# Will this change to a Trainium2 kernel pass its check?

The kernel runs 3 model parts in a row (gemma1b, dsv2, olmo1) on the 8 cores of one Trainium2 chip. It is written with Tile and Bass and kept as a source tree under src/, which a build step joins into one file. The check builds it, runs it in the instruction-level simulator with the race detector on, and compares the outputs with a reference. The source before the change passes.

## The change

~~~diff
--- a/src/gemma1b/turn_x.py
+++ b/src/gemma1b/turn_x.py
@@ -16,13 +16,16 @@
     e = ts(k.dve, out, src, gain, ALU.mult) if kt in SHARE else activate(k, out, src, ACT.Copy, scale=gain)
     k.banks.free[b] = e
     k.m.setdefault("xT", []).append(e)
+def _rest(n):
+    return range(4 * n, min(4 * n + 4, KT))
 def turn_rest(k, n, bank):
-    tiles_ = range(4 * n, min(4 * n + 4, KT))
     k.pe.wait(k.m["x"][2], k.banks.free[bank])
-    for kt in tiles_:
-        t = turn(k, k.banks.turn(bank, 128, 128, 128 * (kt - 4 * n)), k.sb["x_tok"][:, 2, bass.ds(kt, 128, step=KT)], k.c["ident"], mark=kt == tiles_[-1])
-    k.act.wait(t, k.m["g_a"])
-    for kt in tiles_:
+    for kt in _rest(n):
+        k.m["rest", n] = turn(k, k.banks.turn(bank, 128, 128, 128 * (kt - 4 * n)), k.sb["x_tok"][:, 2, bass.ds(kt, 128, step=KT)],
+                              k.c["ident"], mark=kt == _rest(n)[-1])
+def evict_rest(k, n, bank):
+    k.act.wait(k.m["rest", n], k.m["g_a"])
+    for kt in _rest(n):
         src, gain = k.banks.turn(bank, 128, 128, 128 * (kt - 4 * n)), k.g["g_a"][:, kt : kt + 1]
         e = activate(k, k.sb["xT"][:, kt, 256:384], src, ACT.Copy, scale=gain)
     k.banks.free[bank] = e
--- a/src/phases/attention.py
+++ b/src/phases/attention.py
@@ -13,9 +13,9 @@
     inputs.load_tables(k)
     act_tables.use(k, "exp")
     consts.fill(k)
+    inputs.load_own(k)
     inputs.pad(k)
     consts.load_gains(k)
-    inputs.load_own(k)
     consts.load_rotation(k)
     d_inputs.load_small(k)
     consts.load_tables(k)
@@ -27,9 +27,8 @@
     for k0 in (0, 3, 6):
         inputs.load_up(k, "w_gate", 0, k0, k0 + 3)
     inputs.load_x48(k)
-    for k0 in (0, 3, 6):
+    for k0 in (0, 3):
         inputs.load_up(k, "w_up", 0, k0, k0 + 3)
-    inputs.load_up(k, "w_gate", 1, 0, 9)
 def turn_and_project_keys(k):
     warm(k, 8, 5)
     consts.first_gain(k)
@@ -59,35 +58,43 @@
     qkv.project(k, "q", 0)
     qkv.scales(k, "q", 0)
     tables.build_queries(k, 1, 0)
+    turn_x.token_scales(k, 0, 2)
+    warm(k, 2, 6)
     qkv.turn_rotated(k, "k", 0, 0)
+    warm(k, 2, 6)
+    qkv.rotate(k, "q", 0, 0)
     qkv.turn_rotated(k, "k", 1, 1)
-    qkv.rotate(k, "q", 0, 0)
+    qkv.project(k, "v", 0)
+    qkv.values(k, 0)
     turn_x.token_squares(k, 2)
-    turn_x.token_scales(k, 0, 3)
+    qkv.turn_rotated(k, "q", 0, 0)
     turn_x.turn_rest(k, 0, 6)
-    qkv.project(k, "v", 0)
-    qkv.turn_rotated(k, "q", 0, 0)
-    qkv.values(k, 0)
     turn_x.turn_rest(k, 1, 4)
     attend.scores(k, 0, 2)
     attend.softmax(k, 0, 2)
     qkv.project(k, "v", 1)
-    turn_x.turn_rest(k, 2, 6)
     qkv.values(k, 1)
+    turn_x.evict_rest(k, 0, 6)
+    turn_x.evict_rest(k, 1, 4)
+    warm(k, 4, 1)
+    attend.turn_probs(k, 0, 5)
+    turn_x.turn_rest(k, 2, 3)
+    turn_x.evict_rest(k, 2, 3)
+    warm(k, 2, 1)
+    attend.mix(k, 0, 7)
     turn_x.token_ew(k, 2, 3)
-    qkv.project(k, "k", 2)
-    attend.turn_probs(k, 0, 5)
-    qkv.scales(k, "k", 2)
-    attend.mix(k, 0, 7)
-    qkv.project(k, "q", 1)
     out.partial(k, 0, ((0, 0, 3, False), (2, 3, 2, True), (3, 5, 2, False), (5, 7, 2, True)))
 def second_queries(k):
+    qkv.project(k, "k", 2)
+    qkv.scales(k, "k", 2)
+    turn_x.own_ew(k, 1, 7)
     qkv.rotate(k, "k", 2, 1)
-    turn_x.own_ew(k, 1, 7)
+    qkv.project(k, "q", 1)
     tables.build_queries(k, 1, 1)
     qkv.scales(k, "q", 1)
     qkv.rotate(k, "q", 1, 0)
     qkv.project(k, "v", 2)
+    turn_x.token_scales(k, 2, 3)
     qkv.turn_rotated(k, "k", 2, 1)
     qkv.values(k, 2)
     consts.turn_gains(k, 5)
@@ -108,8 +115,9 @@
     first_loads(k)
     turn_and_project_keys(k)
     first_queries(k)
-    inputs.load_up(k, "w_up", 1, 0, 9, k.m["w parts", 0].ready)
-    d_inputs.load_kv(k)
+    inputs.load_up(k, "w_up", 0, 6, 9, k.m["w parts", 0].ready)
+    for name in ("w_gate", "w_up"):
+        inputs.load_up(k, name, 1, 0, 9)
     second_queries(k)
     residual(k)
     act_tables.use(k, "gelu")
--- a/src/phases/mlp.py
+++ b/src/phases/mlp.py
@@ -4,7 +4,8 @@
 from src.gemma1b import attend, finish, inputs, mlp, out
 UP = ((0, 2), (1, 3))
 def stream_for_dsv2(k):
-    inputs.load_down(k, 0, 3, k.m["hT", 1].ready)
+    d_inputs.load_kv(k, k.m["hT", 0])
+    inputs.load_down(k, 0, 3)
     inputs.load_down(k, 3, 7)
     d_inputs.load_tiles(k, "w_q", 0, 16, [k.m["head scale", "q", 1], k.m["xo"]])
     d_inputs.load_tiles(k, "w_lift", 0, 4)
@@ -28,7 +29,7 @@
         up(g, j)
         for step in last_group(k, n):
             step()
-        for i in {2: (0,), 3: (1,), 4: (2, 3), 5: (4, 5), 6: (6,), 7: (7,), 8: (8,)}.get(n, ()):
+        for i in {7: (0, 1), 8: (2, 3), 9: (4,), 10: (5, 6), 11: (7,), 12: (8,)}.get(n, ()):
             fold.fold_tile(k, "wkv", i)
     act_tables.use(k, "exp")
     d_inputs.pad(k, [k.m["x1", 2], k.m["y_attn", 1]])
~~~

## Review

The diff reorders first_queries, second_queries and the weight loads in src/phases/attention.py, and splits turn_rest into a turn and an evict_rest. This read asks in what order the phase functions stand around those hunks, and which banks each turn_rest call names.

~~~text
$ cat -n src/phases/attention.py | sed -n '1,80p'
1	from src.common import act_tables, consts
2	from src.common.warm import warm
3	from src.dsv2 import inputs as d_inputs
4	from src.gemma1b import attend, inputs, out, qkv, tables, turn_x
5	def first_loads(k):
6	    k.read_core_index()
7	    consts.load_ident(k)
8	    inputs.load_x(k, 0)
9	    consts.load_gain(k)
10	    inputs.load_x(k, 1)
11	    inputs.load_head_gains(k)
12	    inputs.load_keys(k)
13	    inputs.load_tables(k)
14	    act_tables.use(k, "exp")
15	    consts.fill(k)
16	    inputs.pad(k)
17	    consts.load_gains(k)
18	    inputs.load_own(k)
19	    consts.load_rotation(k)
20	    d_inputs.load_small(k)
21	    consts.load_tables(k)
22	    k.exchange.prime()
23	    inputs.load_qkv(k, "w_q", k.m["x"][1])
24	    inputs.load_qkv(k, "w_v")
25	    inputs.load_last_x(k)
26	    inputs.load_out(k)
27	    for k0 in (0, 3, 6):
28	        inputs.load_up(k, "w_gate", 0, k0, k0 + 3)
29	    inputs.load_x48(k)
30	    for k0 in (0, 3, 6):
31	        inputs.load_up(k, "w_up", 0, k0, k0 + 3)
32	    inputs.load_up(k, "w_gate", 1, 0, 9)
33	def turn_and_project_keys(k):
34	    warm(k, 8, 5)
35	    consts.first_gain(k)
36	    turn_x.pick(k)
37	    turn_x.token_squares(k, 0)
38	    for kt in range(9):
39	        turn_x.turn_tile(k, kt)
40	        if kt > 2:
41	            qkv.keys(k, kt - 3)
42	        if kt == 2:
43	            turn_x.token_squares(k, 1)
44	            warm(k, 4, 5)
45	        if kt == 4:
46	            tables.spread_gains(k, 1)
47	        if kt > 4:
48	            tables.build_keys(k, 1, kt - 5)
49	    for kt in range(6, 9):
50	        qkv.keys(k, kt)
51	def first_queries(k):
52	    turn_x.token_ew(k, 0, 2)
53	    turn_x.own_ew(k, 0, 7)
54	    warm(k, 4, 5)
55	    qkv.scales(k, "k", 0)
56	    qkv.rotate(k, "k", 0, 0)
57	    qkv.scales(k, "k", 1)
58	    qkv.rotate(k, "k", 1, 1)
59	    qkv.project(k, "q", 0)
60	    qkv.scales(k, "q", 0)
61	    tables.build_queries(k, 1, 0)
62	    qkv.turn_rotated(k, "k", 0, 0)
63	    qkv.turn_rotated(k, "k", 1, 1)
64	    qkv.rotate(k, "q", 0, 0)
65	    turn_x.token_squares(k, 2)
66	    turn_x.token_scales(k, 0, 3)
67	    turn_x.turn_rest(k, 0, 6)
68	    qkv.project(k, "v", 0)
69	    qkv.turn_rotated(k, "q", 0, 0)
70	    qkv.values(k, 0)
71	    turn_x.turn_rest(k, 1, 4)
72	    attend.scores(k, 0, 2)
73	    attend.softmax(k, 0, 2)
74	    qkv.project(k, "v", 1)
75	    turn_x.turn_rest(k, 2, 6)
76	    qkv.values(k, 1)
77	    turn_x.token_ew(k, 2, 3)
78	    qkv.project(k, "k", 2)
79	    attend.turn_probs(k, 0, 5)
80	    qkv.scales(k, "k", 2)
~~~

The lines show the old order of calls to line 80: turn_rest used banks 6, 4, 6, and the change makes them 6, 4, 3 with evictions delayed. They do not show what the callees wait on. This read opens turn_x.py, named by the diff, and asks what token_squares, token_scales, token_ew, own_ew and turn_rest wait on and which banks and marks each one sets.

~~~text
$ cat -n src/gemma1b/turn_x.py | sed -n '1,75p'
1	import concourse.bass as bass
2	from src.common.kit import ACT, ALU, F32
3	from src.common.ops import activate, copy, mm, rsqrt, ts, turn
4	from src.gemma1b.config import EPS, KT, OWN
5	SHARE = (0, 2, 4, 6, 8)
6	TURN = (0, 7, 6)
7	def turn_tile(k, kt):
8	    b = TURN[kt % 3]
9	    k.pe.wait(k.m["ident"], k.banks.free[b])
10	    for i in range(2):
11	        k.pe.wait(k.m["x"][i])
12	        t = turn(k, k.banks.turn(b, 128, 128, 128 * i), k.sb["x_tok"][:, i, bass.ds(kt, 128, step=KT)], k.c["ident"], mark=i == 1)
13	    out, src, gain = k.sb["xT"][:, kt, 0:256], k.banks.turn(b, 128, 256), k.g["g_a"][:, kt : kt + 1]
14	    lane = k.dve if kt in SHARE else k.act
15	    lane.wait(t, k.m["g_a"])
16	    e = ts(k.dve, out, src, gain, ALU.mult) if kt in SHARE else activate(k, out, src, ACT.Copy, scale=gain)
17	    k.banks.free[b] = e
18	    k.m.setdefault("xT", []).append(e)
19	def turn_rest(k, n, bank):
20	    tiles_ = range(4 * n, min(4 * n + 4, KT))
21	    k.pe.wait(k.m["x"][2], k.banks.free[bank])
22	    for kt in tiles_:
23	        t = turn(k, k.banks.turn(bank, 128, 128, 128 * (kt - 4 * n)), k.sb["x_tok"][:, 2, bass.ds(kt, 128, step=KT)], k.c["ident"], mark=kt == tiles_[-1])
24	    k.act.wait(t, k.m["g_a"])
25	    for kt in tiles_:
26	        src, gain = k.banks.turn(bank, 128, 128, 128 * (kt - 4 * n)), k.g["g_a"][:, kt : kt + 1]
27	        e = activate(k, k.sb["xT"][:, kt, 256:384], src, ACT.Copy, scale=gain)
28	    k.banks.free[bank] = e
29	    k.m.setdefault("xT rest", []).append(e)
30	def pick(k):
31	    k.m["pick"] = copy(k.dve, k.sb.tiny("pick", [128, 64], F32)[:], k.c["ident"][:, bass.ds(k.dve_pid % 2, 64, step=2)])
32	def token_squares(k, i):
33	    sb = k.sb
34	    if i == 0:
35	        sb.tiny("x_ssq", [128, 3], F32)
36	    k.act.wait(k.m["x"][i])
37	    k.m["x_ssq", i] = activate(k, sb["junk"][:, i, :], sb["x_tok"][:, i, :], ACT.Square, accum=sb["x_ssq"][:, i : i + 1])
38	def token_ew(k, i0, i1):
39	    sb, c = k.sb, slice(i0, i1)
40	    if i0 == 0:
41	        for n in ("x_w", "x_r", "x_ew"):
42	            sb.tiny(n, [128, 3], F32)
43	    k.dve.wait([k.m["x_ssq", i] for i in range(i0, i1)])
44	    a = ts(k.dve, sb["x_w"][:, c], sb["x_ssq"][:, c], 1.0 / 1152, ALU.mult, EPS, ALU.add)
45	    k.dve.wait(a)
46	    b = ts(k.dve, sb["x_ew"][:, c], sb["x_w"][:, c], EPS, ALU.mult)
47	    for i in range(i0, i1):
48	        k.m["ew", i] = b
49	def token_scales(k, i0, i1):
50	    sb, r = k.sb, k.sb["x_r"][:, i0:i1]
51	    k.act.wait([k.m["x_ssq", i] for i in range(i0, i1)], k.m["eps"])
52	    e = rsqrt(k, r, r, sb["x_ssq"][:, i0:i1], 1.0 / 1152, sb["eps"][:])
53	    for i in range(i0, i1):
54	        k.m["r", i] = e
55	def own_ew(k, i, bank):
56	    sb, n = k.sb, 64 * (2 - i)
57	    if i == 0:
58	        sb.tiny("q_ew", [128, 2], F32)
59	    out = k.banks.acc(bank, n, 1)
60	    for part, j in enumerate((0, 1) if i == 0 else (2,)):
61	        k.pe.wait(k.m["ew", j], k.m["pick"], k.banks.free[bank])
62	        t = mm(k, out[64 * part : 64 * part + 64, :], sb["pick"][:], sb["x_ew"][:, j : j + 1], True, True, mark=True)
63	    k.dve.wait(t)
64	    k.m["q ew", i] = k.banks.free[bank] = copy(k.dve, sb["q_ew"][0:n, i : i + 1], out)
65	def own_x(k, bank):
66	    k.pe.wait(k.m["x48"], k.banks.free[bank])
67	    for kt in range(KT):
68	        t = turn(k, k.banks.turn(bank, 128, OWN, OWN * kt), k.sb["x48"][:, 128 * kt : 128 * kt + 128], k.c["ident"][0:48, 0:48], mark=kt == KT - 1)
69	    k.dve.wait(t)
70	    k.m["xo"] = k.banks.free[bank] = copy(k.dve, k.sb["xo"][:], k.banks.turn(bank, 128, 432).rearrange("p (k t) -> p k t", k=KT))
~~~

turn_rest sets free[bank] only at line 28, so banks 6 and 4 keep an old mark between the new turn_rest and evict_rest; token_scales sets r per tile. These lines do not show who else takes those banks. This read opens qkv.py and asks which banks and marks project, values, turn_rotated, scales and rotate use.

~~~text
$ cat -n src/gemma1b/qkv.py | sed -n '1,80p'
1	import concourse.bass as bass
2	from src.common.kit import ACT, ALU, F32
3	from src.common.ops import activate, copy, mm, rsqrt, stt, tt, turn
4	from src.gemma1b.config import KT
5	BANK = {("k", 0): 2, ("k", 1): 3, ("k", 2): 4, ("q", 0): 5, ("q", 1): 6, ("v", 0): 7, ("v", 1): 0, ("v", 2): 1}
6	def _mm(k, what, i, kt):
7	    w, n = k.sb[f"w_{what}"][:, kt, :], _rows(what, i)
8	    if what == "q":
9	        x = k.sb["xT"][:, kt, bass.ds(k.pe_parity + 256 * i, n, step=2)]
10	    else:
11	        x = k.sb["xT"][:, kt, 128 * i : 128 * i + 128]
12	    return mm(k, k.banks.acc(BANK[what, i], n, 256), x, w, kt == 0, kt == KT - 1, mark=kt == KT - 1)
13	def keys(k, kt):
14	    k.pe.wait(k.m["xT"][kt], k.m["w_k"], [k.banks.free[BANK["k", i]] for i in range(2)])
15	    for i in range(2):
16	        k.m["proj", "k", i] = _mm(k, "k", i, kt)
17	def project(k, what, i):
18	    late = i == 2 or (what, i) == ("q", 1)
19	    k.pe.wait(k.m["xT rest" if late else "xT"], k.m[f"w_{what}"], k.banks.free[BANK[what, i]])
20	    for kt in range(KT):
21	        k.m["proj", what, i] = _mm(k, what, i, kt)
22	def values(k, i):
23	    bank = BANK["v", i]
24	    k.act.wait(k.m["proj", "v", i], k.m["r", i])
25	    e = activate(k, k.sb["v"][:, i, :], k.banks.acc(bank, 128, 256), ACT.Copy, scale=k.sb["x_r"][:, i : i + 1])
26	    k.banks.free[bank] = e
27	    k.m.setdefault("v", []).append(e)
28	def _rows(what, i):
29	    return 64 if (what, i) == ("q", 1) else 128
30	def _scale(k, what, i):
31	    n, at = _rows(what, i), i + 3 * (what == "q")
32	    return k.sb["h_ssq"][0:n, at : at + 1], k.sb["h_rr"][0:n, at : at + 1]
33	def scales(k, what, i):
34	    sb, n = k.sb, _rows(what, i)
35	    if "h_ssq" not in sb.tensors:
36	        sb.tiny("h_ssq", [128, 5], F32), sb.tiny("h_rr", [128, 5], F32)
37	    src, (ssq, rr) = k.banks.acc(BANK[what, i], n, 256), _scale(k, what, i)
38	    k.act.wait(k.m["proj", what, i], k.m.get("junk"))
39	    a = k.m["junk"] = activate(k, sb["junk"][0:n, 0, 0:256], src, ACT.Square, accum=ssq)
40	    ew, ew_ready = (sb["x_ew"], k.m["ew", i]) if what == "k" else (sb["q_ew"], k.m["q ew", i])
41	    k.act.wait(a, ew_ready)
42	    k.m["head scale", what, i] = rsqrt(k, rr, rr, ssq, 1.0 / 256, ew[0:n, i : i + 1])
43	def rotate(k, what, i, slot):
44	    sb, dve, pool, n = k.sb, k.dve, k.pool, _rows(what, i)
45	    src, (_, rr) = k.banks.acc(BANK[what, i], n, 256), _scale(k, what, i)
46	    dve.wait(k.m["head scale", what, i], k.m["table", what] if what == "k" else k.m["table", what, i], k.m.get(("t free", slot)))
47	    c, s = "c" + what, "s" + what
48	    t1, t2, kr = sb["t1"][0:n, slot, :], sb["t2"][0:n, slot, :], sb["kr"][0:n, slot, :]
49	    stt(dve, t1, src, rr, sb[c][0:n, i, :], ALU.mult, ALU.mult)
50	    a = stt(dve, t2, src, rr, sb[s][0:n, i, :], ALU.mult, ALU.mult)
51	    k.banks.free[BANK[what, i]] = a
52	    pool.wait(a, k.m.get(("kr free", slot)))
53	    tt(pool, kr[:, 0:128], t1[:, 0:128], t2[:, 128:256], ALU.subtract)
54	    k.m["t free", slot] = k.m["kr", what, i] = tt(pool, kr[:, 128:256], t1[:, 128:256], t2[:, 0:128], ALU.add)
55	def turn_rotated(k, what, i, slot):
56	    sb, n, bank = k.sb, _rows(what, i), BANK[what, i]
57	    k.pe.wait(k.m["kr", what, i], k.banks.free[bank])
58	    for half in (0, 1):
59	        t = turn(k, k.banks.turn(bank, 128, n, n * half), sb["kr"][0:n, slot, 128 * half : 128 * half + 128], k.c["ident"][0:n, 0:n], mark=half == 1)
60	    k.m["kr free", slot] = t
61	    k.dve.wait(t)
62	    e = copy(k.dve, sb[f"{what}T"][:, :, 128 * i : 128 * i + n], k.banks.turn(bank, 128, 2 * n).rearrange("p (h t) -> p h t", h=2))
63	    k.banks.free[bank] = e
64	    k.m.setdefault(f"{what}T", []).append(e)
~~~

In qkv.py the BANK table gives v1 bank 0, v2 bank 1, q1 bank 6, q0 bank 5, and rotate waits kr free and t free by slot. Unanswered: what the added warm calls do to banks 6 and 1, which build_queries and project also name. This read opens warm.py, imported at attention.py line 2, and asks whether warm waits for and marks its bank.

~~~text
$ cat -n src/common/warm.py | sed -n '1,20p'
1	from src.common.ops import mm
2	def warm(k, n, bank):
3	    k.pe.wait(k.m["ones"], k.banks.free[bank])
4	    ones = k.sb["ones"][:]
5	    for _ in range(n):
6	        t = mm(k, k.banks.acc(bank, 128, 512), ones, ones.unsqueeze(1).to_broadcast([128, 4, 128]), True, True, mark=_ == n - 1)
7	    k.banks.free[bank] = t
~~~

build_queries is called with bank 1 at attention.py line 61, and two of the added warm calls name bank 1 after it. This read opens tables.py, imported at attention.py line 4, and asks which engine last reads bank 1 there and where its free mark is set.

~~~text
$ cat -n src/gemma1b/tables.py | sed -n '1,45p'
1	from src.common.kit import ALU
2	from src.common.ops import mm, tt
3	def spread_gains(k, bank):
4	    k.pe.wait(k.m["g_n"], k.m["ones"], k.banks.free[bank])
5	    k.m["head gains"] = mm(k, k.banks.acc(bank, 128, 512), k.sb["ones"][0:1, :], k.sb["head_gains"][0:1, :], True, True, mark=True)
6	def _build(k, bank, first, names, sources, rows, tiles, parts):
7	    gains = k.banks.acc(bank, 128, 256, first)
8	    for part in parts:
9	        i, half = divmod(part, 2)
10	        out, x = k.sb[names[i]][rows, tiles, 128 * half : 128 * half + 128], k.sb[sources[i]][rows, tiles, :]
11	        g = gains[rows, 128 * half : 128 * half + 128].unsqueeze(1).to_broadcast(list(x.shape))
12	        e = tt(k.dve, out, x, g, ALU.mult)
13	    k.banks.free[bank] = e
14	    return e
15	def build_keys(k, bank, part):
16	    k.dve.wait(k.m["head gains"], k.m["cos"])
17	    k.m["table", "k"] = _build(k, bank, 0, ("ck", "sk"), ("cos", "sin"), slice(0, 128), slice(0, 3), [part])
18	def build_queries(k, bank, i):
19	    k.dve.wait(k.m["head gains"], k.m["own"])
20	    k.m["table", "q", i] = _build(k, bank, 256, ("cq", "sq"), ("cos_q", "sin_q"), slice(0, (128, 64)[i]), slice(i, i + 1), range(4))
~~~

warm.py line 6 writes 512 columns of its bank; spread_gains keeps head gains in bank 1, and build_queries reads columns from 256 there, waiting only for head gains and own. Hazards: that overwrite; unfinished banks 6 and 4; load order and memory of w_gate, w_up, wkv; evictions blocking act. Which overflow guard and banks does attend.py, called in the hunk, hold?

~~~text
$ cat -n src/gemma1b/attend.py | sed -n '1,75p'
1	from src.common.ops import act_copy, copy, mm, turn
2	from src.common.softmax import row_softmax
3	from src.gemma1b.config import SCALE
4	ROWS = (128, 64)
5	BLOCKS = (2, 3)
6	def scores(k, a, bank):
7	    sb, n, keys = k.sb, ROWS[a], 128 * BLOCKS[a]
8	    k.pe.wait(k.m["kT"][0 : BLOCKS[a]], k.m["qT"][a], k.m["own"], k.banks.free[bank])
9	    s = k.banks.acc(bank, n, keys)
10	    mm(k, s, k.c["ident"][0:n, 0:n], sb["mask"][0:n, a, 0:keys], True, False)
11	    for half in (0, 1):
12	        t = mm(k, s, sb["qT"][:, half, 128 * a : 128 * a + n], sb["kT"][:, half, 0:keys], False, half == 1, mark=half == 1)
13	    k.m["scores", a] = (s, t, sb["prob"][0:n, a, 0:keys], sb["probn"][0:n, a, 0:keys])
14	def softmax(k, a, bank):
15	    (k.m["prob", a],), (k.banks.free[bank],) = row_softmax(k, f"g{a}", [k.m["scores", a]], SCALE)
16	def turn_probs(k, a, bank):
17	    sb, n, blocks = k.sb, ROWS[a], BLOCKS[a]
18	    k.pe.wait(k.m["prob", a], k.banks.free[bank])
19	    for i in range(blocks):
20	        t = turn(k, k.banks.turn(bank, 128, n, n * i), sb["probn"][0:n, a, 128 * i : 128 * i + 128], k.c["ident"][0:n, 0:n], mark=i == blocks - 1)
21	    out, src = sb["probT"][:, 0:blocks, 128 * a : 128 * a + n], k.banks.turn(bank, 128, blocks * n).rearrange("p (i t) -> p i t", i=blocks)
22	    lane = (k.dve, k.act)[a]
23	    lane.wait(t)
24	    k.m["probT", a] = k.banks.free[bank] = copy(lane, out, src) if a == 0 else act_copy(k, out, src)
25	def mix(k, a, bank):
26	    sb, n, blocks = k.sb, ROWS[a], BLOCKS[a]
27	    k.pe.wait(k.m["probT", a], k.m["v"][0:blocks], k.banks.free[bank])
28	    for half in (0, 1):
29	        for i in range(blocks):
30	            t = mm(k, k.banks.acc(bank, 128, n, n * half), sb["v"][:, i, 128 * half : 128 * half + 128],
31	                   sb["probT"][:, i, 128 * a : 128 * a + n], i == 0, i == blocks - 1, mark=i == blocks - 1)
32	    out = sb["mixT"][:, :, 128 * a : 128 * a + n]
33	    if a:
34	        k.act.wait(t)
35	        k.m["mixT", a] = k.banks.free[bank] = act_copy(k, out, k.banks.acc(bank, 128, 2 * n).rearrange("p (h t) -> p h t", h=2))
36	    else:
37	        k.dve.wait(t)
38	        for half in (0, 1):
39	            src = k.banks.acc(bank, 128, n, n * half).rearrange("p (g s t) -> p g s t", g=2, s=8)
40	            k.m["mixT", a] = k.banks.free[bank] = copy(k.dve, out[:, half].rearrange("p (s g t) -> p g s t", s=8, g=2), src)
~~~

attend.py takes each bank as an argument; the diff gives scores and softmax bank 2 in the gap, and turn_probs and mix banks 5 and 7 after it, so banks 6 and 4 stay unshared there. attend.py shows no overflow guard and hands the scores to row_softmax. This grep asks where softmax, acc, ones and head gains stand in src, and where the load, memory and fold functions of the diff's other hunks are defined.

~~~text
$ grep -rnE 'def (row_softmax|acc|turn|load_up|load_down|load_kv|load_own|load_x48|pad|fold_tile|load_tiles|fill|tiny|partial|mm)\b|reduce_max|ALU\.max|negate|"head_gains"|\["ones"\]|"w parts"|psum_tensor|alloc_psum' src
src/olmo1/attend.py:23:    a = tt(dve, top[:], top[:], new, ALU.max)
src/gemma1b/inputs.py:33:def load_x48(k):
src/gemma1b/inputs.py:38:def load_up(k, name, part, k0, k1, after=()):
src/gemma1b/inputs.py:42:def load_down(k, k0, k1, after=()):
src/gemma1b/inputs.py:48:def pad(k):
src/gemma1b/inputs.py:54:        batch.load(k.sb["head_gains"][0:1, 256 * i : 256 * i + 256], k.ins[f"gemma1b_{name}"].rearrange("(a c) -> a c", a=1))
src/gemma1b/inputs.py:56:def load_own(k):
src/gemma1b/tables.py:4:    k.pe.wait(k.m["g_n"], k.m["ones"], k.banks.free[bank])
src/gemma1b/tables.py:5:    k.m["head gains"] = mm(k, k.banks.acc(bank, 128, 512), k.sb["ones"][0:1, :], k.sb["head_gains"][0:1, :], True, True, mark=True)
src/gemma1b/plan.py:11:    at = row("D", 0, ("mask", [128, 2, 384], BF), ("cos", [128, 3, 128], BF), ("sin", [128, 3, 128], BF), ("head_gains", [1, 512], BF),
src/gemma1b/finish.py:22:    ones = [sb["twos"][:] if kt < 7 else sb["ones"][:] for kt in range(KT)]
src/gemma1b/out.py:6:def partial(k, a, places):
src/gemma1b/out.py:23:    k.m["w parts", a] = k.exchange.scatter(flat("w_dst"), flat("w_src"), "R p S f -> S p R f", after=parts)
src/gemma1b/out.py:25:    k.pe.wait(k.m["w parts", a], k.banks.free[bank])
src/phases/attention.py:111:    inputs.load_up(k, "w_up", 1, 0, 9, k.m["w parts", 0].ready)
src/common/warm.py:3:    k.pe.wait(k.m["ones"], k.banks.free[bank])
src/common/warm.py:4:    ones = k.sb["ones"][:]
src/common/arena.py:20:    def tiny(self, name, shape, dtype):
src/common/banks.py:4:        self.f32 = [nc.alloc_psum_tensor(f"bank{b}", [128, 512], mybir.dt.float32) for b in range(8)]
src/common/banks.py:7:    def acc(self, b, n, cols, first=0):
src/common/banks.py:9:    def turn(self, b, n, cols, first=0):
src/common/consts.py:47:def fill(k):
src/common/ops.py:2:def mm(k, out, lhsT, rhs, start, stop, mark=False):
src/common/ops.py:5:def turn(k, out, in_, ident, mark=False):
src/common/ops.py:28:    return k.dve.done(k.nc.vector.reduce_max(out=out, in_=a, axis=X))
src/common/softmax.py:3:def row_softmax(k, name, parts, scale):
src/common/norms.py:20:    sums, t = column_sums(k, bank, pieces, ones or k.sb["ones"][:], [ready, k.m["ones"]])
src/common/norms.py:27:    k.pe.wait(ready, k.m["ones"], k.banks.free[bank])
src/common/norms.py:29:        t = mm(k, out, sq[:, i, :], k.sb["ones"][:, 0:1], i == 0, i == sq.shape[1] - 1, mark=i == sq.shape[1] - 1)
src/dsv2/inputs.py:11:def load_kv(k, after=()):
src/dsv2/inputs.py:15:def load_tiles(k, name, k0, k1, after=()):
src/dsv2/inputs.py:18:def load_up(k, name, k0, k1, after):
src/dsv2/inputs.py:21:def pad(k, after):
src/dsv2/inputs.py:29:def load_down(k, hidden, after):
src/dsv2/fold.py:9:def fold_tile(k, what, j):
src/dsv2/out.py:29:    k.pe.wait(k.m["x2_sq", g], k.m["ones"], k.banks.free[bank])
src/dsv2/out.py:31:        t = mm(k, k.banks.acc(bank, 128, 1), sb["x2_sq"][:, m, _cols(g)], sb["ones"][:, 0:1], m == 0, m == 1, mark=m == 1)
~~~

The grep shows banks.py line 4 allocating eight fixed PSUM tensors, row_softmax in softmax.py, reduce_max in ops.py, and loads in two inputs.py files. Overwritten bank 1 gains would scale query scores, so overflow decides between wrong values and NaN. This read asks whether row_softmax subtracts a row maximum before the exponent.

~~~text
$ cat -n src/common/softmax.py | sed -n '1,40p'
1	from src.common.kit import ACT, ALU, F32
2	from src.common.ops import activate, rowmax, ts
3	def row_softmax(k, name, parts, scale):
4	    top, total = k.sb.tiny(f"{name}_top", [128, len(parts)], F32), k.sb.tiny(f"{name}_sum", [128, len(parts)], F32)
5	    column = lambda t, i, s: t[0 : s.shape[0], i : i + 1]
6	    maxima = []
7	    for i, (s, ready, _, _) in enumerate(parts):
8	        k.dve.wait(ready)
9	        maxima.append(rowmax(k, column(top, i, s), s))
10	    for i, (s, _, _, _) in enumerate(parts):
11	        k.dve.wait(maxima[i])
12	        maxima[i] = ts(k.dve, column(top, i, s), column(top, i, s), -scale, ALU.mult)
13	    reads = []
14	    for i, (s, _, e, _) in enumerate(parts):
15	        k.act.wait(maxima[i])
16	        reads.append(activate(k, e, s, ACT.Exp, scale=scale, bias=column(top, i, s), accum=column(total, i, s)))
17	    done = []
18	    for i, (s, _, e, p) in enumerate(parts):
19	        k.dve.wait(reads[i])
20	        a = k.dve.done(k.nc.vector.reciprocal(column(total, i, s), column(total, i, s)))
21	        k.dve.wait(a)
22	        done.append(ts(k.dve, p, e, column(total, i, s), ALU.mult))
23	    return done, reads
~~~

Yes: softmax.py lines 9, 12 and 16 subtract the row maximum, so larger scores need not overflow. Still open are the moved loads of load_own, load_up and load_kv. This read opens src/gemma1b/inputs.py, to which the grep pointed, and asks which queue each load takes, what it waits on and whether pad writes where load_own loads.

~~~text
$ cat -n src/gemma1b/inputs.py | sed -n '1,75p'
1	import numpy as np
2	import concourse.bass as bass
3	from src.common.consts import NEVER, Batch, inline
4	from src.common.stream import tiles
5	from src.gemma1b.config import FF, GROUPS, HIDDEN, KT, PAD, PARTS, WINDOW
6	def masks():
7	    out = []
8	    for p in (0, 1):
9	        gap = np.arange(p, 384, 2)[:, None] - np.arange(384)[None, :]
10	        out.append(np.where((gap >= 0) & (gap < WINDOW), 0.0, NEVER))
11	    return np.stack(out, axis=1)
12	def load_x(k, *tiles_):
13	    x = k.ins["gemma1b_x"].rearrange("(i p) d -> p i d", p=128)
14	    for i in tiles_:
15	        batch = Batch(k, k.act, f"x{i}")
16	        batch.load(k.sb["x_tok"][:, i, :], x[:, i, :])
17	        k.m.setdefault("x", []).append(batch.mark())
18	def load_last_x(k):
19	    k.m["x"].append(k.stream.load(k.sb["x_tok"][:, 2, :], k.ins["gemma1b_x"][256:384, :]))
20	def _by_row(k, name):
21	    return k.sb[name][:], k.ins[f"gemma1b_{name}"].rearrange("(p k) c -> p k c", k=KT)
22	def load_keys(k):
23	    batch = Batch(k, k.act, "w_k")
24	    batch.load(*_by_row(k, "w_k"))
25	    k.m["w_k"] = batch.mark()
26	def load_qkv(k, name, after=()):
27	    k.m[name] = k.stream.load(*_by_row(k, name), after)
28	def load_tables(k):
29	    batch = Batch(k, k.act, "cos")
30	    for name in ("cos", "sin"):
31	        batch.load(k.sb[name][:], k.ins[f"gemma1b_{name}"].rearrange("(i p) d -> p i d", p=128))
32	    k.m["cos"] = batch.mark()
33	def load_x48(k):
34	    x, x48 = k.ins["gemma1b_x"], k.sb["x48"]
35	    k.m["x48"] = [k.stream.load(x48[16 * g : 16 * g + 16, :], x[bass.ds(k.sp_pid * 16 + 128 * g, 16), :]) for g in range(GROUPS)]
36	def load_out(k):
37	    k.m["w_o"] = k.stream.load(k.sb["w_o"][:], tiles(k.ins["gemma1b_w_o"], 0, 2))
38	def load_up(k, name, part, k0, k1, after=()):
39	    c0, c1 = PARTS[part]
40	    out = k.sb[name][:, FF * k0 : FF * k1].rearrange("p (k c) -> p k c", c=FF)[:, :, c0:c1]
41	    k.m.setdefault((name, part), []).append(k.stream.load(out, tiles(k.ins[f"gemma1b_{name}"], k0, k1)[:, :, c0:c1], after))
42	def load_down(k, k0, k1, after=()):
43	    down, n, full = k.ins["gemma1b_w_down"], HIDDEN[-1][1], min(k1, 6)
44	    if k0 < full:
45	        k.m.setdefault("w_down", []).append(k.stream.load(k.sb["w_down"][:, k0:full, :], tiles(down, k0, full), after))
46	    if k1 == 7:
47	        k.m.setdefault("w_down", []).append(k.stream.load(k.sb["w_down"][0:n, 6, :], down[768:864, :], after))
48	def pad(k):
49	    for name in ("w_gate", "w_up"):
50	        k.m["pad"] = k.pool.done(k.nc.gpsimd.memset(k.sb[name][:, KT * FF : KT * FF + PAD], 0.0))
51	def load_head_gains(k):
52	    batch = Batch(k, k.act, "gemma_gains")
53	    for i, name in enumerate(("g_kn", "g_qn")):
54	        batch.load(k.sb["head_gains"][0:1, 256 * i : 256 * i + 256], k.ins[f"gemma1b_{name}"].rearrange("(a c) -> a c", a=1))
55	    k.m["g_n"] = batch.mark()
56	def load_own(k):
57	    sb, c = k.sb, Batch(k, k.pool, "gemma_own")
58	    own, mask = bass.ds(k.pool_pid % 2, 1), inline(k, "gemma_mask", masks())
59	    for name in ("cos", "sin"):
60	        src, t = k.ins[f"gemma1b_{name}"].rearrange("(i two) d -> i two d", two=2), sb[f"{name}_q"]
61	        c.load(t[:, 0:1, :], src[0:128, own, :])
62	        c.load(t[0:64, 1:2, :], src[128:192, own, :])
63	    c.load(sb["mask"][:, 0:1, 0:256], mask[0:128, own, 0:256])
64	    c.load(sb["mask"][0:64, 1:2, :], mask[128:192, own, :])
65	    k.m["own"] = c.mark()
~~~

inputs.py shows load_up and load_down on k.stream, load_own filling its own tables and pad only columns past KT*FF of w_gate and w_up. It does not show memory placement. load_down lost hT 1, while load_kv gained hT 0. This read opens mlp.py from the diff and asks when fold_tile consumes wkv.

~~~text
$ cat -n src/phases/mlp.py | sed -n '1,60p'
1	from src.common import act_tables
2	from src.dsv2 import fold
3	from src.dsv2 import inputs as d_inputs
4	from src.gemma1b import attend, finish, inputs, mlp, out
5	UP = ((0, 2), (1, 3))
6	def stream_for_dsv2(k):
7	    inputs.load_down(k, 0, 3, k.m["hT", 1].ready)
8	    inputs.load_down(k, 3, 7)
9	    d_inputs.load_tiles(k, "w_q", 0, 16, [k.m["head scale", "q", 1], k.m["xo"]])
10	    d_inputs.load_tiles(k, "w_lift", 0, 4)
11	    d_inputs.load_tiles(k, "w_o", 0, 16)
12	def gemma1b_down(k, g, banks=(0, 1, 2)):
13	    for c in range(3):
14	        mlp.down_part(k, g, c, banks[c], c == 1)
15	def last_group(k, n):
16	    return {
17	        0: [lambda: attend.turn_probs(k, 1, 4), lambda: attend.mix(k, 1, 5)],
18	        1: [lambda: out.partial(k, 1, ((6, 0, 5, False), (7, 5, 4, True))), lambda: fold.turn_tables(k, 4)],
19	        9: [lambda: out.late_residual(k, 0, 4, 5)],
20	        11: [lambda: out.late_residual(k, 1, 4, 5)],
21	        12: [lambda: out.late_residual(k, 2, 4, 5)],
22	        13: [lambda: out.late_residual(k, 3, 4, 5)],
23	    }.get(n, [])
24	def gemma1b_mlp(k):
25	    up = lambda g, j: mlp.up_tile(k, g, j, UP[j % 2])
26	    late = lambda j: mlp.late_tile(k, 2, j, UP[j % 2])
27	    for n, (g, j) in enumerate([(g, j) for js in (range(4), range(4, 7)) for g in (0, 1) for j in js]):
28	        up(g, j)
29	        for step in last_group(k, n):
30	            step()
31	        for i in {2: (0,), 3: (1,), 4: (2, 3), 5: (4, 5), 6: (6,), 7: (7,), 8: (8,)}.get(n, ()):
32	            fold.fold_tile(k, "wkv", i)
33	    act_tables.use(k, "exp")
34	    d_inputs.pad(k, [k.m["x1", 2], k.m["y_attn", 1]])
35	    for n, bank in enumerate((4, 5, 6, 7, 4, 5)):
36	        mlp.down_part(k, n // 3, n % 3, bank, n % 3 == 1)
37	        if n > 2:
38	            fold.fold_tile(k, "wq", n - 3)
39	    d_inputs.zero_down(k)
40	    fold.fold_lift(k)
41	    late(0)
42	    finish.start(k, 0, 7)
43	    fold.fold_tile(k, "wq", 3)
44	    late(1)
45	    finish.end(k, 0, 4)
46	    fold.fold_tile(k, "wq", 4)
47	    late(2)
48	    finish.send(k, 0, 5)
49	    fold.fold_tile(k, "wq", 5)
50	    late(3)
51	    finish.start(k, 1, 6)
52	    fold.fold_tile(k, "wq", 6)
53	    late(4)
54	    finish.end(k, 1, 7)
55	    fold.fold_tile(k, "wq", 7)
56	    fold.fold_tile(k, "wq", 8)
57	    late(5)
58	    finish.send(k, 1, 4)
59	    late(6)
60	    act_tables.use(k, "gelu")
~~~

mlp.py moves fold_tile of wkv from steps 2 to 8 to steps 7 to 12; it does not show where hT is set. This read opens plan.py, found by the grep, and asks which bytes w_down, w_gate, w_up and x_tok occupy.

~~~text
$ cat -n src/gemma1b/plan.py | sed -n '1,45p'
1	from src.common.kit import BF, F32
2	from src.gemma1b.config import EACH, FF, GROUPS, KT, OWN, PAD
3	BLOCK = 8704
4	def place(k):
5	    row = k.sb.row
6	    row("A", 0, ("x_tok", [128, 3, 1152], BF), ("xT", [128, 9, 384], BF), ("w_k", [128, 9, 256], BF), ("w_v", [128, 9, 256], BF),
7	        ("w_q", [128, 9, 256], BF), ("w_o", [128, 2, 1152], BF),
8	        *((f"w_{way}{a}", [128, 8, 9, 16 - 8 * a], BF) for way in ("src", "dst") for a in (0, 1)))
9	    row("B", 0, ("w_gate", [128, KT * FF + PAD], BF), ("w_up", [128, KT * FF + PAD], BF), ("w_down", [128, 7, 1152], BF))
10	    row("C", 22656, ("junk", [128, 3, 1152], BF), ("x48", [48, 1152], BF))
11	    at = row("D", 0, ("mask", [128, 2, 384], BF), ("cos", [128, 3, 128], BF), ("sin", [128, 3, 128], BF), ("head_gains", [1, 512], BF),
12	             ("ck", [128, 3, 256], F32), ("sk", [128, 3, 256], F32), ("cq", [128, 2, 256], F32), ("sq", [128, 2, 256], F32),
13	             ("kT", [128, 2, 384], BF), ("qT", [128, 2, 192], BF), ("v", [128, 3, 256], BF), ("t1", [128, 2, 256], F32),
14	             ("t2", [128, 2, 256], F32), ("kr", [128, 2, 256], BF), ("prob", [128, 2, 384], F32), ("probn", [128, 2, 384], BF),
15	             ("probT", [128, 3, 192], BF))
16	    at = row("D", at, ("mixT", [128, 2, 192], BF), ("cos_q", [128, 2, 128], BF), ("sin_q", [128, 2, 128], BF))
17	    assert at <= 32768
18	    at = row("D", 32768, ("xo", [128, KT, OWN], BF), ("x1", [128, KT, OWN], F32), ("nsq", [128, KT, OWN], BF), ("yg", [128, KT, OWN], F32))
19	    for g in range(GROUPS):
20	        at = row("D", at, (f"h_src{g}", [128, KT, EACH], BF), (f"yr_src{g}", [128, KT + 2, EACH], BF))
21	    at = row("D", at, ("y0_tok", [16, 1152], BF))
22	    assert at <= 43712
23	    for g in range(GROUPS):
24	        row("D", BLOCK * g + 4096, (f"y_src{g}", [128, 8, KT, EACH], BF), (f"y_dst{g}", [128, 8, KT, EACH], BF))
25	    row("D", BLOCK * 2, ("hT2", [128, 8, KT, EACH], BF), ("hid2", [128, 7, 128], BF), ("gate2", [128, 7, 128], BF))
26	    at = row("D", 43712, *((f"hT{g}", [128, 8, KT, EACH], BF) for g in (0, 1)), *((f"hid{g}", [128, 7, 128], BF) for g in (0, 1)),
27	             ("act1", [128, 2, 128], BF))
28	    assert at <= 58304
~~~

plan.py gives w_gate, w_up and w_down consecutive places in row B and hT0 in row D; it does not show tenants from other models. The least settled point is load_kv receiving the hT 0 object itself, where old code passed load_kv no mark and load_down hT 1 .ready. How do stream loads and waits in src/common treat an exchange object and its ready field?

~~~text
$ grep -rnE 'ready\b|def (wait|load|scatter|gather|done|_flatten|flatten|__iter__|need|mark|prime)|after\b|wait_ge|sem_clear|class |isinstance|alloc_semaphore' src/common
src/common/finished.py:1:class Finished:
src/common/finished.py:3:        self.k, self.sem = k, k.tc.alloc_semaphore("finished")
src/common/finished.py:7:        sem = self.landed[name] = self.k.tc.alloc_semaphore(f"landed_{name}")
src/common/finished.py:13:    def done(self):
src/common/kit.py:14:class Kit:
src/common/arena.py:5:class Arena:
src/common/banks.py:2:class Banks:
src/common/stream.py:4:class Stream:
src/common/stream.py:7:        self.ring = [k.tc.alloc_semaphore(f"stream{i}") for i in range(depth)]
src/common/stream.py:8:    def load(self, out, in_, after=()):
src/common/stream.py:10:        sp.wait(after)
src/common/lanes.py:1:class Mark:
src/common/lanes.py:4:class Lane:
src/common/lanes.py:7:        self.sem = tc.alloc_semaphore(f"lane_{name}")
src/common/lanes.py:9:    def done(self, inst):
src/common/lanes.py:14:    def wait(self, *marks):
src/common/lanes.py:20:            self.eng.wait_ge(sem, value)
src/common/lanes.py:26:        if isinstance(m, (list, tuple)):
src/common/consts.py:24:class Batch:
src/common/consts.py:26:        self.lane, self.sem, self.count = lane, k.tc.alloc_semaphore(name), 0
src/common/consts.py:27:    def load(self, out, in_):
src/common/consts.py:30:    def mark(self):
src/common/consts.py:32:def load_ident(k):
src/common/consts.py:37:def load_gain(k):
src/common/consts.py:41:def load_tables(k):
src/common/consts.py:59:def load_gains(k):
src/common/consts.py:66:def load_rotation(k):
src/common/exchange.py:4:class Exchange:
src/common/exchange.py:8:    def _send(self, after, out, in_, **word):
src/common/exchange.py:10:        pool.wait(after)
src/common/exchange.py:12:        arrived, read = self.k.tc.alloc_semaphore(f"arrived{n}"), self.k.tc.alloc_semaphore(f"read{n}")
src/common/exchange.py:16:        mark.ready = after
src/common/exchange.py:19:    def prime(self):
src/common/exchange.py:24:        self.all_read.append(self.gather(landing[:], sb["prime_src"][:], "R p c -> S p R c", after=[self.k.m["prime_src"]]))
src/common/exchange.py:25:    def gather(self, out, in_, word, after=()):
src/common/exchange.py:26:        return self._send(after, out, in_, repeat=word)
src/common/exchange.py:27:    def scatter(self, out, in_, word, after=()):
src/common/exchange.py:28:        return self._send(after, out, in_, rearrange=word)
src/common/softmax.py:7:    for i, (s, ready, _, _) in enumerate(parts):
src/common/softmax.py:8:        k.dve.wait(ready)
(51 lines in all)
~~~

The grep shows exchange.py line 16 storing ready as a field of a mark, stream.py line 10 handing after to sp.wait, and lanes.py line 20 waiting on a value with wait_ge; it does not show arrival counts or other tenants of row B. What does the check report, given that warm overwrites the head gains in bank 1 before build_queries reads them for index 1?

## Verdict

1. The change delays evictions, adds warm calls on banks 6 and 1, and moves loads and wkv folds.
2. Bank 1: spread_gains (tables.py:5) leaves the gains in 512 columns. build_queries(k, 1, 0) and, in second_queries, build_queries(k, 1, 1) read columns 256 to 511 (lines 7, 18-20). The old listing lines 46-80 put no warm on bank 1 between them. Now warm(k, 4, 1) and warm(k, 2, 1) do: warm.py:3 waits for ones and free[1], which holds the first reader's mark and then that of the first warm, and line 6 overwrites 512 columns with products of ones. This fires.
3. The overwrite is ordered: own_ew(k, 1, 7) follows warm on pe, and dve waits for it (turn_x.py:63) before the second build_queries. Hence no race.
4. Query tables for index 1 hold cos_q and sin_q times a constant instead of the gains; scores for those rows change. softmax.py:9-16 subtracts the maximum, so NaN is unlikely. Wrong values follow.
5. Banks 6 and 4: between their turns and evictions the other callees use banks 2 (the diff) and 0 (qkv.py:5); closed. kr slots: rotate waits kr free (qkv.py:52); closed. token_scales(k, 2, 3) precedes values(k, 2); closed.
6. load_kv waits on a mark (exchange.py:16, stream.py:10), later than before. The lost hT 1 wait on w_down, arrival counts and wkv placement stay open, weighed as likely harmless.

Forecast: wrong values.

## The check

~~~text
tile_stack_gemma1b_dsv2_olmo1.py: 47 modules, 1840 lines
Relative error of output 0 in the simulator: 4.889e-01
Relative error of output 1 in the simulator: 6.809e-03
Relative error of output 2 in the simulator: 7.753e-03
E   AssertionError: relative error 4.889373e-01 > 2e-2 in output 0
E   assert 0.4889373123600394 < 0.02
1 failed
~~~

## Finding the cause

The check reports relative error 4.889e-01 in output 0 against 2e-2, with outputs 1 and 2 at 6.809e-03 and 7.753e-03, which fits lost query gains. A replacement bank must hold no pending result. This read of the changed attention.py asks which banks are named before and after the two warm calls on bank 1, up to the second build_queries.

~~~text
$ cat -n src/phases/attention.py | sed -n '50,125p'
50	def first_queries(k):
51	    turn_x.token_ew(k, 0, 2)
52	    turn_x.own_ew(k, 0, 7)
53	    warm(k, 4, 5)
54	    qkv.scales(k, "k", 0)
55	    qkv.rotate(k, "k", 0, 0)
56	    qkv.scales(k, "k", 1)
57	    qkv.rotate(k, "k", 1, 1)
58	    qkv.project(k, "q", 0)
59	    qkv.scales(k, "q", 0)
60	    tables.build_queries(k, 1, 0)
61	    turn_x.token_scales(k, 0, 2)
62	    warm(k, 2, 6)
63	    qkv.turn_rotated(k, "k", 0, 0)
64	    warm(k, 2, 6)
65	    qkv.rotate(k, "q", 0, 0)
66	    qkv.turn_rotated(k, "k", 1, 1)
67	    qkv.project(k, "v", 0)
68	    qkv.values(k, 0)
69	    turn_x.token_squares(k, 2)
70	    qkv.turn_rotated(k, "q", 0, 0)
71	    turn_x.turn_rest(k, 0, 6)
72	    turn_x.turn_rest(k, 1, 4)
73	    attend.scores(k, 0, 2)
74	    attend.softmax(k, 0, 2)
75	    qkv.project(k, "v", 1)
76	    qkv.values(k, 1)
77	    turn_x.evict_rest(k, 0, 6)
78	    turn_x.evict_rest(k, 1, 4)
79	    warm(k, 4, 1)
80	    attend.turn_probs(k, 0, 5)
81	    turn_x.turn_rest(k, 2, 3)
82	    turn_x.evict_rest(k, 2, 3)
83	    warm(k, 2, 1)
84	    attend.mix(k, 0, 7)
85	    turn_x.token_ew(k, 2, 3)
86	    out.partial(k, 0, ((0, 0, 3, False), (2, 3, 2, True), (3, 5, 2, False), (5, 7, 2, True)))
87	def second_queries(k):
88	    qkv.project(k, "k", 2)
89	    qkv.scales(k, "k", 2)
90	    turn_x.own_ew(k, 1, 7)
91	    qkv.rotate(k, "k", 2, 1)
92	    qkv.project(k, "q", 1)
93	    tables.build_queries(k, 1, 1)
94	    qkv.scales(k, "q", 1)
95	    qkv.rotate(k, "q", 1, 0)
96	    qkv.project(k, "v", 2)
97	    turn_x.token_scales(k, 2, 3)
98	    qkv.turn_rotated(k, "k", 2, 1)
99	    qkv.values(k, 2)
100	    consts.turn_gains(k, 5)
101	    turn_x.own_x(k, 2)
102	def residual(k):
103	    out.over_heads(k, 0, 0)
104	    out.first_norm(k, 0, 3)
105	    out.second_start(k, 0)
106	    qkv.turn_rotated(k, "q", 1, 0)
107	    out.second_squares(k, 0)
108	    out.second_start(k, 1)
109	    out.second_end(k, 0, 7)
110	    out.second_squares(k, 1)
111	    attend.scores(k, 1, 3)
112	    out.second_end(k, 1, 5)
113	    attend.softmax(k, 1, 3)
114	def gemma1b_attention(k):
115	    first_loads(k)
116	    turn_and_project_keys(k)
117	    first_queries(k)
118	    inputs.load_up(k, "w_up", 0, 6, 9, k.m["w parts", 0].ready)
119	    for name in ("w_gate", "w_up"):
120	        inputs.load_up(k, name, 1, 0, 9)
121	    second_queries(k)
122	    residual(k)
123	    act_tables.use(k, "gelu")
~~~

The printed lines 79 and 83 warm bank 1, line 93 reads it, and bank 7 is named by values(k, 0) at line 68 through qkv.py:5 and next by mix at line 84. So bank 7 holds no pending result at either warm call. Does moving both warm calls to bank 7 bring output 0 under the limit?

The check names output 0 with relative error 4.889e-01. spread_gains (tables.py:5) writes the head gains into 512 columns of bank 1, where they must last until build_queries(k, 1, 1) at attention.py:93 reads columns 256 to 511. The change added warm(k, 4, 1) at line 79 and warm(k, 2, 1) at line 83. At line 79 the mark in free[1] is that of build_queries(k, 1, 0), line 60, and at line 83 that of the first warm (warm.py:7), so warm.py:3 lets them go although a second reader is still to come, and warm.py:6 overwrites the whole bank with products of ones. The second build then multiplies cos_q and sin_q by that constant instead of the gains. Its waits at tables.py:19 are long met, and pe and dve are ordered by own_ew, so nothing else reports it.

~~~diff
--- a/src/phases/attention.py
+++ b/src/phases/attention.py
@@ -76,11 +76,11 @@
     qkv.values(k, 1)
     turn_x.evict_rest(k, 0, 6)
     turn_x.evict_rest(k, 1, 4)
-    warm(k, 4, 1)
+    warm(k, 4, 7)
     attend.turn_probs(k, 0, 5)
     turn_x.turn_rest(k, 2, 3)
     turn_x.evict_rest(k, 2, 3)
-    warm(k, 2, 1)
+    warm(k, 2, 7)
     attend.mix(k, 0, 7)
     turn_x.token_ew(k, 2, 3)
     out.partial(k, 0, ((0, 0, 3, False), (2, 3, 2, True), (3, 5, 2, False), (5, 7, 2, True)))
~~~

The check likely passes, with output 0 back near the other two errors, below 2e-2. The gains in bank 1 survive to line 93. Bank 7 is free after values(k, 0), and mix follows both warm calls on pe, so no race or cycle is expected.

~~~text
tile_stack_gemma1b_dsv2_olmo1.py: 47 modules, 1840 lines
Relative error of output 0 in the simulator: 5.175e-03
Relative error of output 1 in the simulator: 6.809e-03
Relative error of output 2 in the simulator: 7.753e-03
1 passed
~~~

The fix was run again with one part left out at a time (lines of the changed kernel):
- src/phases/attention.py:79: needed; without it: E   AssertionError: relative error 4.889373e-01 > 2e-2 in output 0
- src/phases/attention.py:83: needed; without it: E   AssertionError: relative error 4.889373e-01 > 2e-2 in output 0

## Why

spread_gains (src/gemma1b/tables.py:5) puts the head gains in bank 1, and build_queries reads them there at src/phases/attention.py:60 and again at line 93. The change placed warm on bank 1 at lines 79 and 83. warm.py:3 waits for free[1]: at line 79 the mark of the first build_queries, at line 83 that of the first warm. Neither covers the second read, and warm.py:6 overwrites all 512 columns. Output 0 had an error of 4.889e-01; with both calls on bank 7 it was 5.175e-03, and leaving either on bank 1 gave 4.889373e-01 again. The runs do not isolate the second build_queries as the reader; the source lines show that.

In these runs, a warm on bank 1 between the two build_queries calls failed, and keeping warm off bank 1 between them held.

Read before the verdict: src/phases/attention.py:1-80, src/gemma1b/turn_x.py:1-75, src/gemma1b/qkv.py:1-80, src/common/warm.py:1-20, src/gemma1b/tables.py:1-45, src/gemma1b/attend.py:1-75, src/common/softmax.py:1-40, src/gemma1b/inputs.py:1-75, src/phases/mlp.py:1-60, src/gemma1b/plan.py:1-45.
